# Will this change to a Trainium2 kernel pass its check?

The kernel runs 3 model parts in a row (fnetb, mingru, cerebras) on the 8 cores of one Trainium2 chip. It is written with Tile and Bass and kept as a source tree under src/, which a build step joins into one file. The check builds it, runs it in the instruction-level simulator with the race detector on, and compares the outputs with a reference. The source before the change passes.

## The change

~~~diff
--- a/src/cerebras/cache.py
+++ b/src/cerebras/cache.py
@@ -5,7 +5,7 @@
 FULL = 8
 KEY_CHUNKS = (8, 4)
 RAW = [("raw_key", 0), ("raw_key", 1), ("raw_key", 2), ("raw_key", 3), ("raw_val", 0), ("raw_val", 1), ("raw_val", 2),
-       ("raw_key", 0), ("raw_val", 0), ("raw_val", 1), ("raw_low", 0), ("raw_low", 1)]
+       ("raw_key", 0), ("raw_wa", 0), ("raw_wa", 1), ("raw_wa", 2), ("raw_wa", 3)]
 def one_head(env, source, shared):
     parity = env.consts.parity(env.nc.sync)
     if shared:
--- a/src/cerebras/plan.py
+++ b/src/cerebras/plan.py
@@ -6,7 +6,7 @@
     "keys_shared": ("key", 32768, [64, 128], BF16),
     "raw_key": ("key", 32768, [16, 128], BF16, 4),
     "raw_val": ("val", 36864, [16, 128], BF16, 3),
-    "raw_low": ("val", 12288, [16, 128], BF16, 2),
+    "raw_wa": ("wa", 18432, [16, 128], BF16, 4),
     "values": ("val", 0, [4, 4, 128], BF16, 12),
     "w_q": ("wa", 0, [BLOCKS, 256], BF16),
     "w_k": ("wa", 6144, [BLOCKS, 256], BF16),
--- a/src/fnetb/norm_a.py
+++ b/src/fnetb/norm_a.py
@@ -9,7 +9,7 @@
     with env.exchange.open(x1[:, OTHER, :]) as port:
         moments, rstd = mean_and_rstd(env, x, EPS)
         center(env, [normed[:, c * CHUNK : (c + 1) * CHUNK] for c in range(2)], x, moments, rstd)
-        for _ in range(3):
+        for _ in range(2):
             keep_columns(env)
         outs = [x1[:, OWN, m * P : (m + 1) * P] for m in range(BLOCKS)]
         turn_out(env, normed[:], outs, 0, "fnetb_g_a0", "fnetb_b_a0")
--- a/src/fnetb/norm_b.py
+++ b/src/fnetb/norm_b.py
@@ -1,6 +1,7 @@
 from src.common.env import ALU
 from src.common.halves import add_halves
 from src.common.norms import mean_and_rstd
+from src.common.vectors import keep_columns
 from src.fnetb.config import CHUNK, EPS
 def norm_b(env):
     nc = env.nc
@@ -10,5 +11,6 @@
     moments, rstd = mean_and_rstd(env, [total[:, c * CHUNK : (c + 1) * CHUNK] for c in range(2)], EPS)
     nc.vector.scalar_tensor_tensor(total[:], total[:], moments[:, 0:1], gain[:], ALU.subtract, ALU.mult)
     nc.vector.scalar_tensor_tensor(y[:], total[:], rstd[:], bias[:], ALU.mult, ALU.add)
+    keep_columns(env)
     env.put(y0=y)
 
--- a/src/schedule.py
+++ b/src/schedule.py
@@ -54,23 +54,23 @@
     ("c.load", values_in(5, 9)),
     ("f.columns", lambda env: spread_columns(env, 7, 0)),
     ("f.columns", lambda env: spread_columns(env, 2, 1)),
-    ("f.columns", lambda env: spread_columns(env, 3, 2)),
     ("f.norm_a", norm_a),
-    ("f.rows", fnetb_loads.spread_rows),
     ("table", table(ACT.Gelu_apprx_tanh)),
-    ("c.bias", cerebras_loads.pick_biases),
-    ("m.place", lambda env: env.consts.spread_place(7)),
     ("f.up", fnetb_block.up),
     ("f.down", fnetb_block.down),
+    ("f.rows", fnetb_loads.spread_rows),
+    ("m.place", lambda env: env.consts.spread_place(7)),
     ("table", table(ACT.Silu)),
-    ("c.keys", keys_turned(0, "aaa")),
+    ("c.keys", keys_turned(0, "aa")),
+    ("f.columns", lambda env: spread_columns(env, 3, 2)),
     ("f.norm_b", norm_b),
-    ("warm", warm(30, 1)),
+    ("warm", warm(8, 1)),
     ("m.norm_a", lambda env: mingru_norms.norm_a(env, None)),
     ("m.scans", scans_and_ends),
     ("m.side", side_branch),
     ("m.weigh", weigh_scans),
-    ("c.keys", keys_turned(3, "aaaaaa")),
+    ("c.keys", keys_turned(2, "aaaaaa")),
+    ("c.bias", cerebras_loads.pick_biases),
     ("warm", warm(10, 1)),
     ("m.start", start_states),
     ("c.load", keys_in(7, 8)),
@@ -79,24 +79,25 @@
     ("m.finish", finish_scans),
     ("m.out", out_proj),
     ("hold", hold("m.theirs")),
-    ("m.norm_m", lambda env: mingru_norms.norm_m(env, keys_turned(9, "aaa"))),
-    ("c.load", keys_in(10, 12)),
-    ("c.load", keys_in(8, 10)),
-    ("c.load", values_in(0, 3)),
-    ("c.load", cerebras_loads.load_up),
+    ("m.norm_m", lambda env: mingru_norms.norm_m(env, keys_turned(8, "aaaa"))),
+    ("c.load", keys_in(8, 12)),
+    ("c.load", values_in(0, 5)),
+    ("c.load", values_in(9, 11)),
     ("m.gate_up", mingru_block.gate_up),
     ("c.clear", clear_spread),
     ("m.down", mingru_block.down),
     ("c.clear", cerebras_norms.clear_slots),
-    ("c.keys", keys_turned(12, "adadada")),
+    ("c.keys", keys_turned(12, "aaaaaa")),
     ("c.hand_over", hand_over),
-    ("c.keys", keys_turned(19, "adada")),
+    ("c.keys", keys_turned(18, "dadada")),
     ("warm", warm(24)),
     ("c.norm_a", cerebras_norms.norm_a),
     ("hold", hold("x")),
-    ("c.load", values_in(9, 12)),
-    ("c.load", values_in(3, 5)),
+    ("c.load", values_in(11, 12)),
     ("c.load", cerebras_loads.load_out),
+    ("f.store", lambda env: store_tokens(env, 0, env.get("y0")[:])),
+    ("m.store", lambda env: store_tokens(env, 1, env.get("y1")[:])),
+    ("c.load", cerebras_loads.load_up),
     ("c.query", query_and_key),
     ("c.query", spread_query),
     ("c.new", new_scores),
@@ -119,8 +120,6 @@
     ("c.norm_m", cerebras_norms.norm_m),
     ("hold", hold("x2")),
     ("c.load", cerebras_loads.load_down),
-    ("f.store", lambda env: store_tokens(env, 0, env.get("y0")[:])),
-    ("m.store", lambda env: store_tokens(env, 1, env.get("y1")[:])),
     ("c.up", cerebras_block.up),
     ("c.down", cerebras_block.down),
     ("warm", warm(16)),
~~~

## Review

The change moves the raw buffers of the last four chunks in RAW from the val region into the wa region and reorders the schedule. What does src/schedule.py list, in order, and which functions does each entry name?

~~~text
$ cat -n src/schedule.py | sed -n '1,80p'
1	from src.cerebras import block as cerebras_block
2	from src.cerebras import loads as cerebras_loads
3	from src.cerebras import norms as cerebras_norms
4	from src.cerebras.cache import load_keys, load_values, turn_keys
5	from src.cerebras.hand_over import hand_over
6	from src.cerebras.mix import mix, weighted_sum
7	from src.cerebras.out_proj import out_proj as cerebras_out
8	from src.cerebras.qkv import query_and_key, value
9	from src.cerebras.scores import clear_spread, new_scores, scores, spread_query
10	from src.cerebras.softmax import softmax, spread_weights
11	from src.common.env import ACT
12	from src.common.outputs import store_columns, store_tokens
13	from src.common.tables import load_table, warm_up
14	from src.common.vectors import spread_columns
15	from src.fnetb import block as fnetb_block
16	from src.fnetb import loads as fnetb_loads
17	from src.fnetb.norm_a import norm_a
18	from src.fnetb.norm_b import norm_b
19	from src.fnetb.transform import mix_time, mix_width, turn_time
20	from src.mingru import block as mingru_block
21	from src.mingru import loads as mingru_loads
22	from src.mingru import norms as mingru_norms
23	from src.mingru.chain import scans_and_ends, start_states
24	from src.mingru.out_proj import out_proj
25	from src.mingru.recurrence import finish_scans, side_branch, weigh_scans
26	def keys_in(first, last):
27	    return lambda env: load_keys(env, range(first, last))
28	def keys_turned(first, engines):
29	    return lambda env: turn_keys(env, range(first, first + len(engines)), engines)
30	def values_in(first, last):
31	    return lambda env: load_values(env, range(first, last))
32	def hold(mark):
33	    return lambda env: env.stream.hold(mark)
34	def table(function):
35	    return lambda env: load_table(env, function)
36	def warm(products, bank=7):
37	    return lambda env: warm_up(env, products, bank)
38	STAGES = (
39	    ("f.load", fnetb_loads.load_transform),
40	    ("short", lambda env: env.stream.shorten()),
41	    ("f.load", fnetb_loads.load_up),
42	    ("f.load", fnetb_loads.load_down),
43	    ("m.load", mingru_loads.load_gates),
44	    ("warm", warm(36)),
45	    ("f.turn", turn_time),
46	    ("f.mix_time", mix_time),
47	    ("f.mix_width", mix_width),
48	    ("c.load", keys_in(0, 2)),
49	    ("m.load", mingru_loads.load_side_and_out),
50	    ("c.load", keys_in(2, 4)),
51	    ("m.load", mingru_loads.load_gate),
52	    ("c.load", keys_in(4, 7)),
53	    ("m.load", mingru_loads.load_up_and_down),
54	    ("c.load", values_in(5, 9)),
55	    ("f.columns", lambda env: spread_columns(env, 7, 0)),
56	    ("f.columns", lambda env: spread_columns(env, 2, 1)),
57	    ("f.columns", lambda env: spread_columns(env, 3, 2)),
58	    ("f.norm_a", norm_a),
59	    ("f.rows", fnetb_loads.spread_rows),
60	    ("table", table(ACT.Gelu_apprx_tanh)),
61	    ("c.bias", cerebras_loads.pick_biases),
62	    ("m.place", lambda env: env.consts.spread_place(7)),
63	    ("f.up", fnetb_block.up),
64	    ("f.down", fnetb_block.down),
65	    ("table", table(ACT.Silu)),
66	    ("c.keys", keys_turned(0, "aaa")),
67	    ("f.norm_b", norm_b),
68	    ("warm", warm(30, 1)),
69	    ("m.norm_a", lambda env: mingru_norms.norm_a(env, None)),
70	    ("m.scans", scans_and_ends),
71	    ("m.side", side_branch),
72	    ("m.weigh", weigh_scans),
73	    ("c.keys", keys_turned(3, "aaaaaa")),
74	    ("warm", warm(10, 1)),
75	    ("m.start", start_states),
76	    ("c.load", keys_in(7, 8)),
77	    ("c.load", cerebras_loads.load_q),
78	    ("c.load", cerebras_loads.load_kv),
79	    ("m.finish", finish_scans),
80	    ("m.out", out_proj),
~~~

The change ends with entries for stores and loads in the second half of the schedule. What stands in the rest of src/schedule.py after line 80?

~~~text
$ cat -n src/schedule.py | sed -n '81,150p'
81	    ("hold", hold("m.theirs")),
82	    ("m.norm_m", lambda env: mingru_norms.norm_m(env, keys_turned(9, "aaa"))),
83	    ("c.load", keys_in(10, 12)),
84	    ("c.load", keys_in(8, 10)),
85	    ("c.load", values_in(0, 3)),
86	    ("c.load", cerebras_loads.load_up),
87	    ("m.gate_up", mingru_block.gate_up),
88	    ("c.clear", clear_spread),
89	    ("m.down", mingru_block.down),
90	    ("c.clear", cerebras_norms.clear_slots),
91	    ("c.keys", keys_turned(12, "adadada")),
92	    ("c.hand_over", hand_over),
93	    ("c.keys", keys_turned(19, "adada")),
94	    ("warm", warm(24)),
95	    ("c.norm_a", cerebras_norms.norm_a),
96	    ("hold", hold("x")),
97	    ("c.load", values_in(9, 12)),
98	    ("c.load", values_in(3, 5)),
99	    ("c.load", cerebras_loads.load_out),
100	    ("c.query", query_and_key),
101	    ("c.query", spread_query),
102	    ("c.new", new_scores),
103	    ("table", table(ACT.Exp)),
104	    ("c.scores", lambda env: scores(env, 0)),
105	    ("c.scores", lambda env: scores(env, 1)),
106	    ("c.softmax", lambda env: softmax(env, 0)),
107	    ("c.value", value),
108	    ("c.softmax", lambda env: softmax(env, 1)),
109	    ("c.weights", lambda env: spread_weights(env, 0)),
110	    ("c.weights", lambda env: spread_weights(env, 1)),
111	    ("table", table(ACT.Gelu_apprx_tanh)),
112	    ("c.mix", lambda env: weighted_sum(env, 0)),
113	    ("c.mix", lambda env: weighted_sum(env, 1)),
114	    ("c.mix", mix),
115	    ("c.bias", cerebras_loads.spread_bias_down),
116	    ("warm", warm(28)),
117	    ("c.out", cerebras_out),
118	    ("warm", warm(50)),
119	    ("c.norm_m", cerebras_norms.norm_m),
120	    ("hold", hold("x2")),
121	    ("c.load", cerebras_loads.load_down),
122	    ("f.store", lambda env: store_tokens(env, 0, env.get("y0")[:])),
123	    ("m.store", lambda env: store_tokens(env, 1, env.get("y1")[:])),
124	    ("c.up", cerebras_block.up),
125	    ("c.down", cerebras_block.down),
126	    ("warm", warm(16)),
127	    ("c.sum", cerebras_block.finish),
128	    ("c.store", lambda env: store_columns(env, 2, env.get("y2")[:], env.arena.take("cerebras.box"))),
129	)
130	def run(env):
131	    with env.tc.manual_schedule():
132	        for name, stage in STAGES:
133	            with env.nc.named_scope(name):
134	                stage(env)
~~~

The change moves f.rows and m.place behind f.down, and m.place calls spread_place of env.consts. Which instructions does spread_place issue, and on which engines?

~~~text
$ cat -n src/common/consts.py | sed -n '1,78p'
1	import numpy as np
2	from concourse import bass
3	from concourse.masks import make_identity
4	from src.common.env import BF16, CORES, F32, P
5	from src.common.vectors import COLUMNS, CUTS, EARLY_ROWS, ROWS, count, load_vectors
6	BEFORE, NOT_BEFORE, ODD, EVEN = 0, 3, 6, 7
7	PLAN = {
8	    "ident": ("const", 0, [P], BF16),
9	    "ident32": ("const", 256, [P], F32),
10	    "ones": ("const", 768, [P], BF16),
11	    "place_row": ("const", 1024, [9], F32),
12	    "columns_0": ("const", 1088, [count(COLUMNS[: CUTS[1]])], F32),
13	    "columns_1": ("const", 1184, [count(COLUMNS[CUTS[1] : CUTS[2]])], F32),
14	    "columns_2": ("const", 1280, [count(COLUMNS[CUTS[2] :])], F32),
15	    "rows": ("const", 1536, [sum(n for _, n in ROWS)], BF16),
16	    "minus_half": ("const", 7520, [1], F32),
17	    "place_short": ("const", 7552, [9], BF16),
18	    "place": ("const", 7584, [9], F32),
19	    "column_rows_0": ("act", 6144, [P * count(COLUMNS[: CUTS[1]])], BF16),
20	    "column_rows_1": ("act", 18432, [P * count(COLUMNS[CUTS[1] : CUTS[2]])], BF16),
21	    "column_rows_2": ("wb", 16384, [P * count(COLUMNS[CUTS[2] :])], BF16),
22	    "heads": ("act", 29440, [P], BF16),
23	    "zeros": ("zero", 0, [192], BF16),
24	    "early_rows": ("wb", 30208, [sum(n for _, n in EARLY_ROWS)], BF16),
25	}
26	def place_table():
27	    rows = []
28	    for c in range(CORES):
29	        before = [float(q < c // 2) for q in range(3)]
30	        rows.append([*before, *(1.0 - b for b in before), float(c % 2), float(1 - c % 2), float(c % 2)])
31	    return np.array(rows, np.float32)
32	class Consts:
33	    def __init__(self, env):
34	        nc, arena = env.nc, env.arena
35	        self.env = env
36	        self.numbers = {engine: engine.partition_id() for engine in (nc.sync, nc.scalar, nc.vector)}
37	        self.ident32 = arena.take("const.ident32")
38	        make_identity(nc, self.ident32[:])
39	        self.ident = arena.take("const.ident")
40	        nc.vector.tensor_copy(self.ident[:], self.ident32[:])
41	        self.ones = arena.take("const.ones", parts=1)
42	        nc.vector.memset(self.ones[:], 1.0)
43	        self.minus_half = arena.take("const.minus_half")
44	        nc.vector.memset(self.minus_half[:], -0.5)
45	        self.load_place()
46	        self.vectors = load_vectors(env, nc.scalar)
47	        self.zeros = arena.take("const.zeros")
48	        nc.gpsimd.memset(self.zeros[:], 0.0)
49	    def column(self, name, block=0, n=1):
50	        columns, first, size = self.vectors.where[name]
51	        assert block + n <= size
52	        return columns[:, first + block : first + block + n]
53	    def row(self, name, first=0, n=None):
54	        rows, start, size = self.vectors.where[name]
55	        n = size - first if n is None else n
56	        return rows[:, start + first : start + first + n]
57	    def number(self, engine):
58	        return self.numbers[engine]
59	    def parity(self, engine):
60	        return self.number(engine) % 2
61	    def load_place(self):
62	        env = self.env
63	        table = env.nc.inline_tensor(place_table(), name="places")
64	        number = self.number(env.nc.scalar)
65	        self.x_own = env.arena.take("fnetb.x_own")
66	        self.place_row = env.arena.take("const.place_row", parts=1)
67	        sem = env.tc.alloc_semaphore("place")
68	        with env.tc.tile_critical(done={(sem, 32): [self.place_row[:], self.x_own[:]]}):
69	            env.nc.scalar.dma_start(out=self.x_own[:], in_=env.ins["fnetb_x"][bass.ds(number * P, P), :]).then_inc(sem, 16)
70	            env.nc.scalar.dma_start(out=self.place_row[:], in_=table[bass.ds(number, 1), :]).then_inc(sem, 16)
71	    def spread_place(self, bank):
72	        nc, arena = self.env.nc, self.env.arena
73	        short = arena.take("const.place_short", parts=1)
74	        nc.vector.tensor_copy(short[:], self.place_row[:])
75	        ps = arena.bank("place", bank, [9])
76	        nc.tensor.matmul(ps[:], self.ones[:], short[:], start=True, stop=True)
77	        self.place = arena.take("const.place")
78	        nc.vector.tensor_copy(self.place[:], ps[:])
~~~

The change adds keep_columns at the end of norm_b, imported from src/common/vectors.py. What does each keep_columns call consume, with which part and which bank or tile?

~~~text
$ cat -n src/common/vectors.py | sed -n '1,66p'
1	from types import SimpleNamespace
2	from src.common.env import ACT, BF16, P
3	from src.common.products import every
4	COLUMNS = (
5	    ("fnetb_g_a0", 6), ("fnetb_b_a0", 6), ("fnetb_b_m0up", 12),
6	    ("mingru_g_a", 6), ("mingru_b_u", 6), ("mingru_b_f", 6), ("mingru_g_m", 6),
7	    ("cerebras_g_a", 12), ("cerebras_b_a", 12),
8	    ("cerebras_g_m", 12), ("cerebras_b_m", 12), ("cerebras_b_up", 6),
9	)
10	ROWS = (
11	    ("fnetb_b_m0down", 768), ("mingru_b_o", 768), ("cerebras_b_o", 192), ("cerebras_b_v", 384), ("cerebras_b_down", 192),
12	)
13	HEADS = ("cerebras_b_q", "cerebras_b_k")
14	EARLY_ROWS = (("fnetb_g_b0", 768), ("fnetb_b_b0", 768))
15	CUTS = (0, 3, 7, len(COLUMNS))
16	def count(columns):
17	    return sum(n for _, n in columns)
18	def load_vectors(env, engine):
19	    ins, take = env.ins, env.arena.take
20	    where, loads, tiles = {}, [], []
21	    wide = [(name, n * P) for name, n in COLUMNS]
22	    parts = [(f"const.column_rows_{i}", wide[CUTS[i] : CUTS[i + 1]]) for i in range(3)]
23	    for tile, names in (("const.early_rows", EARLY_ROWS), *parts, ("const.rows", ROWS)):
24	        tile = take(tile, parts=1)
25	        tiles.append(tile)
26	        at = 0
27	        for name, n in names:
28	            loads.append((tile[:, at : at + n], ins[name].rearrange("(o n) -> o n", o=1)))
29	            where[name] = (tile, at, n)
30	            at += n
31	    heads = take("const.heads", parts=6)
32	    loads += [(heads[3 * i : 3 * i + 3, :], ins[name].rearrange("(h e) -> h e", e=P)) for i, name in enumerate(HEADS)]
33	    sem = env.tc.alloc_semaphore("vectors")
34	    with env.tc.tile_critical(done={(sem, 16 * len(loads)): [tile[:] for tile in (*tiles, heads)]}):
35	        for out, in_ in loads:
36	            engine.dma_start(out=out, in_=in_).then_inc(sem, 16)
37	    return SimpleNamespace(where=where, heads=heads, waiting=[])
38	def spread_columns(env, bank, part):
39	    v = env.consts.vectors
40	    first, last = CUTS[part : part + 2]
41	    sums = env.arena.bank("columns", bank, [count(COLUMNS[first:last])])
42	    tile = env.arena.take(f"const.columns_{part}")
43	    v.waiting.append((tile, sums))
44	    at = 0
45	    for name, n in COLUMNS[first:last]:
46	        row, begin, size = v.where[name]
47	        for k in range(n):
48	            env.nc.tensor.matmul(sums[:, at + k : at + k + 1], row[:, begin:][:, every(n, k, 0, size)], env.consts.ones[:, :1],
49	                                 start=True, stop=True)
50	        v.where[name] = (tile, at, n)
51	        at += n
52	def keep_columns(env):
53	    tile, sums = env.consts.vectors.waiting.pop(0)
54	    env.nc.vector.tensor_copy(tile[:], sums[:])
55	def turn_heads(env, bank):
56	    turned = env.arena.bank("heads", bank, [2, 3], dtype=BF16)
57	    env.nc.tensor.transpose(turned[:].rearrange("p v h -> p (v h)"), env.consts.vectors.heads[:], env.consts.ident[:6, :6])
58	    return turned
59	def spread_row(env, name, out, bank):
60	    nc = env.nc
61	    n = out.shape[1]
62	    step = 384 if n % 384 == 0 else n
63	    for first in range(0, n, step):
64	        ps = env.arena.bank("spread_row", bank, [step])
65	        nc.tensor.matmul(ps[:], env.consts.ones[:], env.consts.row(name, first, step), start=True, stop=True)
66	        nc.scalar.activation(out[:, first : first + step], ps[:], ACT.Copy)
~~~

The vectors file showed that the PSUM tile of spread_columns stays in its bank until keep_columns pops it. Which PSUM banks do the other stages take, so that a bank shared with a waiting sum can be seen?

~~~text
$ grep -rnE 'bank\(|turn_blocks\(|turn_out\(|spread_row\(|turn_heads\(|mean_and_rstd\(' src
src/common/halves.py:11:            ps = env.arena.bank("other", 2 + c)
src/common/halves.py:24:        ps = env.arena.bank("own", 4 + c)[:, :CHUNK]
src/common/arena.py:37:    def bank(self, name, bank, shape=(512,), dtype=F32, parts=P):
src/common/tables.py:5:    ps = env.arena.bank("warm", bank, [192])
src/common/consts.py:75:        ps = arena.bank("place", bank, [9])
src/common/vectors.py:41:    sums = env.arena.bank("columns", bank, [count(COLUMNS[first:last])])
src/common/vectors.py:55:def turn_heads(env, bank):
src/common/vectors.py:56:    turned = env.arena.bank("heads", bank, [2, 3], dtype=BF16)
src/common/vectors.py:59:def spread_row(env, name, out, bank):
src/common/vectors.py:64:        ps = env.arena.bank("spread_row", bank, [step])
src/common/turns.py:3:def turn_blocks(env, bank, blocks, name="turn"):
src/common/turns.py:5:    turned = env.arena.bank(name, bank, [len(blocks), rows], BF16)
src/common/turns.py:9:def turn_out(env, row, outs, bank, gain, bias=None):
src/common/turns.py:12:    turned = [env.arena.bank("turn", bank + i, [(blocks + 1) // 2, P], BF16) for i in range(2)]
src/common/norms.py:9:def mean_and_rstd(env, chunks, eps):
src/common/norms.py:35:    turn_out(env, normed, out, bank, gain)
src/fnetb/norm_a.py:10:        moments, rstd = mean_and_rstd(env, x, EPS)
src/fnetb/norm_a.py:15:        turn_out(env, normed[:], outs, 0, "fnetb_g_a0", "fnetb_b_a0")
src/fnetb/block.py:10:        ps = env.arena.bank("up", i % 4, [slots.stop - slots.start, P])
src/fnetb/loads.py:20:    spread_row(env, "fnetb_g_b0", gain, 5)
src/fnetb/loads.py:21:    spread_row(env, "fnetb_b_b0", bias, 6)
src/fnetb/norm_b.py:10:    moments, rstd = mean_and_rstd(env, [total[:, c * CHUNK : (c + 1) * CHUNK] for c in range(2)], EPS)
src/fnetb/transform.py:9:        ps = turn_blocks(env, i, [time[:, i, every(TIME_BLOCKS, k)] for k in range(TIME_BLOCKS)])
src/fnetb/transform.py:15:    sums = [env.arena.bank("mix", 2 + j, [2, 256]) for j in range(3)]
src/fnetb/transform.py:27:    outs = [env.arena.bank("width", 5 + c) for c in range(2)]
src/mingru/block.py:12:            ps.append(env.arena.bank("gate_up", bank, [slots.stop - slots.start, P]))
src/mingru/recurrence.py:8:    ps = env.arena.bank("project", bank, [slots.stop - slots.start, P])
src/cerebras/mix.py:9:    ps = env.arena.bank("mix", head, [P])
src/cerebras/mix.py:27:            t = turn_blocks(env, 6 + head, [out[:, head, :]])
src/cerebras/block.py:8:        ps = env.arena.bank("up", 2 + f % 2, [P])
src/cerebras/block.py:19:            ps = env.arena.bank("down", 4 + c)
src/cerebras/block.py:26:    ps = env.arena.bank("sum", 0, [COLS])
src/cerebras/cache.py:44:        turned = turn_blocks(env, 6 + group % 2, [raw[chunk][:, 8 * half + t, :] for t in range(8)], "keys")
src/cerebras/scores.py:15:    ps = env.arena.bank("scores", 2 + head, [P])
src/cerebras/scores.py:27:        ps = env.arena.bank("new", 6 + head, [P])
src/cerebras/out_proj.py:11:        ps = env.arena.bank("out", 0, [COLS])
src/cerebras/loads.py:27:    heads = turn_heads(env, 6)
src/cerebras/loads.py:36:    spread_row(env, "cerebras_b_down", tile, 7)
src/cerebras/softmax.py:23:    turned = env.arena.bank("weights", 4 + head, [4, P], BF16)
src/cerebras/qkv.py:6:    ps = env.arena.bank("project", bank, [P])
(44 lines in all)
~~~

Bank use showed halves.py takes banks 2 + c as other, and the change leaves columns part 2 in bank 3 until norm_b keeps it. Who takes bank 3 in halves.py?

~~~text
$ cat -n src/common/halves.py | sed -n '1,35p'
1	from src.common.env import ACT, ALU, P
2	CHUNK = 384
3	WIDTH = 2 * CHUNK
4	OWN, OTHER = 0, 1
5	def half_sums(env, mine, theirs, part, rest=None, mark=None):
6	    nc = env.nc
7	    mine, theirs = env.arena.take(mine), env.arena.take(theirs)
8	    cols = [slice(c * CHUNK, (c + 1) * CHUNK) for c in range(2)]
9	    with env.exchange.open(theirs[:]) as port:
10	        for c in range(2):
11	            ps = env.arena.bank("other", 2 + c)
12	            part(ps[:, :CHUNK], OTHER, cols[c])
13	            if c:
14	                nc.scalar.activation(mine[:, cols[c]], ps[:, :CHUNK], ACT.Copy)
15	            else:
16	                nc.vector.tensor_copy(mine[:, cols[c]], ps[:, :CHUNK])
17	        port.go(port.swap(mine[:]))
18	        port.receive(16)
19	    if mark:
20	        spot = env.arena.small("spot", [1])
21	        env.marks.set(mark, nc.gpsimd.tensor_copy(spot[:], theirs[:, 0:1]))
22	    own = []
23	    for c in range(2):
24	        ps = env.arena.bank("own", 4 + c)[:, :CHUNK]
25	        part(ps, OWN, cols[c])
26	        if rest:
27	            rest(ps, cols[c])
28	        own.append(ps)
29	    return own, theirs
30	def add_halves(env, own, theirs, out):
31	    added = []
32	    for c, ps in enumerate(own):
33	        cols = slice(c * CHUNK, (c + 1) * CHUNK)
34	        added.append(env.nc.vector.tensor_tensor(out[:, cols], ps, theirs[:, cols], ALU.add))
35	    return added[0]
~~~

The change adds keep_columns at the end of norm_b, and the bank list did not show what norm_b takes before it. Which instructions stand in norm_b.py before the moments, and on which engines?

~~~text
$ cat -n src/fnetb/norm_b.py | sed -n '1,13p'
1	from src.common.env import ALU
2	from src.common.halves import add_halves
3	from src.common.norms import mean_and_rstd
4	from src.fnetb.config import CHUNK, EPS
5	def norm_b(env):
6	    nc = env.nc
7	    (own, theirs), gain, bias = env.get("fnetb_sums", "fnetb_gain", "fnetb_bias")
8	    total, y = env.arena.take("fnetb.sum"), env.arena.take("fnetb.y")
9	    env.marks.set("f.sums", add_halves(env, own, theirs, total))
10	    moments, rstd = mean_and_rstd(env, [total[:, c * CHUNK : (c + 1) * CHUNK] for c in range(2)], EPS)
11	    nc.vector.scalar_tensor_tensor(total[:], total[:], moments[:, 0:1], gain[:], ALU.subtract, ALU.mult)
12	    nc.vector.scalar_tensor_tensor(y[:], total[:], rstd[:], bias[:], ALU.mult, ALU.add)
13	    env.put(y0=y)
~~~

The bank list showed that fnetb up takes banks i % 4; it did not show what fnetb down does. Where does down of src/fnetb/block.py take the halves, and at which point of the order?

~~~text
$ cat -n src/fnetb/block.py | sed -n '1,25p'
1	from src.common.env import ACT, P
2	from src.common.halves import OWN, half_sums
3	from src.common.products import accumulate, add_rows, add_to, every, own_first
4	from src.fnetb.config import BLOCKS, CHUNK, HIDDEN_BLOCKS, OWN_FIRST
5	def up(env):
6	    nc, c = env.nc, env.consts
7	    x1, w_up = env.get("x1", "fnetb_w_up")
8	    hidden = env.arena.take("fnetb.hidden")
9	    for i, (f, slots) in enumerate(own_first(HIDDEN_BLOCKS, OWN_FIRST)):
10	        ps = env.arena.bank("up", i % 4, [slots.stop - slots.start, P])
11	        accumulate(env, ps[:], [(w_up[k][:, every(HIDDEN_BLOCKS, f)], x1[:, slots, k * P : (k + 1) * P]) for k in range(BLOCKS)])
12	        done = nc.scalar.activation(hidden[:, f, slots, :], ps[:], ACT.Gelu_apprx_tanh, bias=c.column("fnetb_b_m0up", f))
13	        if i == OWN_FIRST:
14	            env.marks.set("x1", done)
15	    env.put(hidden=hidden)
16	def down(env):
17	    x1, hidden, w_down = env.get("x1", "hidden", "fnetb_w_down")
18	    def part(out, slot, cols):
19	        accumulate(env, out, [(hidden[:, f, slot, :], w_down[f][:, cols]) for f in range(HIDDEN_BLOCKS)])
20	    def rest(out, cols):
21	        parts = slice(cols.start // BLOCKS, cols.stop // BLOCKS)
22	        for k in range(BLOCKS):
23	            add_to(env, out[:, every(BLOCKS, k)], x1[parts, OWN, k * P : (k + 1) * P], env.consts.ident[parts, parts])
24	        add_rows(env, out, env.consts.row("fnetb_b_m0down", cols.start, CHUNK))
25	    env.put(fnetb_sums=half_sums(env, "fnetb.mine", "fnetb.theirs", part, rest))
~~~

own[1] of fnetb down lies in bank 5 until norm_b adds it, and f.rows now stands between. Does spread_rows take bank 5 with matmuls?

~~~text
$ cat -n src/fnetb/loads.py | sed -n '1,22p'
1	from src.common.env import P
2	from src.common.vectors import spread_row
3	def load_transform(env):
4	    take, ins, stream = env.arena.take, env.ins, env.stream
5	    time, x, width = take("fnetb.time"), env.arena.take_all("fnetb.x"), env.arena.take_all("fnetb.width")
6	    stream.load(time, [(time[:, i, :], ins[name][:, :]) for i, name in enumerate(("fnetb_cos_t", "fnetb_sin_t"))])
7	    rows = ins["fnetb_x"].rearrange("(p k) d -> p k d", p=P)
8	    for i, tile in enumerate(x):
9	        stream.load(tile, [(tile[:], rows[:, 2 * i : 2 * i + 2, :])])
10	    rows = [ins[name].rearrange("(p k) d -> p k d", p=P) for name in ("fnetb_cos_d", "fnetb_sin_d")]
11	    for i, tile in enumerate(width):
12	        stream.load(tile, [(tile[:, j], rows[j][:, 2 * i : 2 * i + 2, :]) for j in range(2)])
13	    env.put(time=time, x=x, width=width, x_own=env.consts.x_own)
14	def load_up(env):
15	    env.put(fnetb_w_up=env.stream.rows("fnetb.w_up", "fnetb_w_m0up"))
16	def load_down(env):
17	    env.put(fnetb_w_down=env.stream.rows("fnetb.w_down", "fnetb_w_m0down"))
18	def spread_rows(env):
19	    gain, bias = env.arena.take("fnetb.gain"), env.arena.take("fnetb.bias")
20	    spread_row(env, "fnetb_g_b0", gain, 5)
21	    spread_row(env, "fnetb_b_b0", bias, 6)
22	    env.put(fnetb_gain=gain, fnetb_bias=bias)
~~~

The read of own comes after the new tile in bank 5 is taken. What do the pages in docs say of tiles at a fixed offset and of their release?

~~~text
$ grep -rnE '[Dd]eadlock|offset=|[Rr]eleased?\b.*(tile|slot)|manual_schedule|cycle of' docs
(library or docs, not printed)
~~~

loads.py line 20 does take bank 5 and line 21 bank 6. The grep in docs pointed to trainium-docs/programming-models/02-tile.md lines 48, 62 and 206. What does the page say a first write over earlier tiles waits for?

~~~text
$ cat -n docs/trainium-docs/programming-models/02-tile.md | sed -n '44,68p'
(library or docs, not printed)
~~~

The grep in docs pointed to trainium-docs/programming-models/02-tile.md lines 184 and 206 on the written order. What does it say of the order in which the instructions of one engine go out?

~~~text
$ cat -n docs/trainium-docs/programming-models/02-tile.md | sed -n '182,210p'
(library or docs, not printed)
~~~

The Tile page (02-tile.md) says that, for tiles placed with offset=, the first write to one is held back until earlier-written tiles on its bytes are used for the last time, and that inside manual_schedule without engines= the instructions of each engine go out as written. Does the build find the cycle of bank 5, the place copy and add_halves?

## Verdict

1. The change moves f.rows and m.place behind f.down. Before, both stood ahead of f.up (schedule.py 59, 62), when no halves were waiting in PSUM.
2. half_sums (halves.py 23-28) leaves own[1] in bank 5; add_halves reads it on vector in norm_b (norm_b.py 9). spread_rows (fnetb/loads.py 20) now writes bank 5 on PE between the two. The Tile page makes that first write wait for own[1]'s last use, add_halves.
3. All engines keep written order (schedule.py 131). PE: the row matmuls of bank 5 (vectors.py 65), then the place matmul (consts.py 76). Vector: the copy of place (consts.py 78), then add_halves.
4. PE waits for add_halves; add_halves stands behind the place copy; the copy waits for the place matmul, which stands behind the rows on PE. This cycle weighs most and should fire.
5. Columns part 2 stays in bank 3 until norm_b, which takes no bank there.

Forecast: deadlock.

## The check

~~~text
tile_stack_fnetb_mingru_cerebras.py: 43 modules, 1458 lines
E   concourse.bass_interp.DeadlockException: Deadlock detected!
E   Tile mingru_w_up_55_481 (needed by I-5118, InstRemoteWaitInc from src/common/stream.py:18) is waiting for a slot of tag 'mingru_w_up_55' (without tag= or offset=, a tile's tag is its name) of pool 'arena' (bufs=1); live tiles on the bytes of that tag's free slots: const_column_rows_2_10_132.
E   Tile ps_spread_row_104_1158 (needed by I-1159, InstMatmult from src/common/vectors.py:65) is waiting for a slot of tag 'ps_spread_row_104' (without tag= or offset=, a tile's tag is its name) of pool 'banks' (bufs=1); live tiles on the bytes of that tag's free slots: ps_own_101_1135.
E   If tiles on the same bytes must be live at the same time, give one of them other bytes, for example with offset= or a larger ring window.
Core 0 deadlocked waiting for tile slot mingru_w_up_55_481 (space=SB, bytes=786432, tag=Some("mingru_w_up_55_arena_95")) in I-5118
Core 0 deadlocked waiting for tile slot ps_spread_row_104_1158 (space=PSUM, bytes=262144, tag=Some("ps_spread_row_104_banks_98")) in I-1159
(cores stuck: [0]; every core's waits and its program are in check.log)
1 failed
~~~

## Finding the cause

The build stopped with the slot of ps_spread_row_104 on the bytes of ps_own_101, and w_up on column_rows_2: the cycle stands. Which instructions of PE and vector does check.log show parked, and does it show one for the place copy or add_halves?

~~~text
$ grep -rnE 'consts.py:7|halves.py:34|vectors.py:(48|54|65)|norm_b.py|cache.py:51|turns.py' check.log
100:Core 0, ins I-1160, InstActivation from src/common/vectors.py:66 deadlocked waiting for instruction I-1159, InstMatmult from src/common/vectors.py:65 to complete in instruction I-1160
101:Core 0, ins I-1162, InstMatmult from src/common/vectors.py:65 deadlocked waiting for instruction I-1159, InstMatmult from src/common/vectors.py:65 to start in instruction I-1162
102:Core 0, ins I-1163, InstActivation from src/common/vectors.py:66 deadlocked waiting for instruction I-1162, InstMatmult from src/common/vectors.py:65 to complete in instruction I-1163
104:Core 0, ins I-1165, InstMatmult from src/common/vectors.py:65 deadlocked waiting for instruction I-1162, InstMatmult from src/common/vectors.py:65 to start in instruction I-1165
105:Core 0, ins I-1166, InstActivation from src/common/vectors.py:66 deadlocked waiting for instruction I-1165, InstMatmult from src/common/vectors.py:65 to complete in instruction I-1166
107:Core 0, ins I-1168, InstMatmult from src/common/vectors.py:65 deadlocked waiting for instruction I-1165, InstMatmult from src/common/vectors.py:65 to start in instruction I-1168
108:Core 0, ins I-1169, InstActivation from src/common/vectors.py:66 deadlocked waiting for instruction I-1168, InstMatmult from src/common/vectors.py:65 to complete in instruction I-1169
110:Core 0, ins I-1174, InstMatmult from src/common/consts.py:76 deadlocked waiting for instruction I-1168, InstMatmult from src/common/vectors.py:65 to start in instruction I-1174
111:Core 0, ins I-1176, InstTensorCopy from src/common/consts.py:78 deadlocked waiting for instruction I-1174, InstMatmult from src/common/consts.py:76 to complete in instruction I-1176
113:Core 0, ins I-1183, InstMatmult from src/common/turns.py:7 deadlocked waiting for instruction I-1168, InstMatmult from src/common/vectors.py:65 to start in instruction I-1183
114:Core 0, ins I-1183, InstMatmult from src/common/turns.py:7 deadlocked waiting for instruction I-1174, InstMatmult from src/common/consts.py:76 to start in instruction I-1183
115:Core 0, ins I-1184, InstMatmult from src/common/turns.py:7 deadlocked waiting for instruction I-1183, InstMatmult from src/common/turns.py:7 to start in instruction I-1184
116:Core 0, ins I-1185, InstMatmult from src/common/turns.py:7 deadlocked waiting for instruction I-1183, InstMatmult from src/common/turns.py:7 to start in instruction I-1185
117:Core 0, ins I-1185, InstMatmult from src/common/turns.py:7 deadlocked waiting for instruction I-1184, InstMatmult from src/common/turns.py:7 to start in instruction I-1185
118:Core 0, ins I-1186, InstMatmult from src/common/turns.py:7 deadlocked waiting for instruction I-1184, InstMatmult from src/common/turns.py:7 to start in instruction I-1186
119:Core 0, ins I-1186, InstMatmult from src/common/turns.py:7 deadlocked waiting for instruction I-1183, InstMatmult from src/common/turns.py:7 to start in instruction I-1186
[cut]
~~~

The build message named the row tile over own; the banks open for the rows at that point are to be chosen. Which banks does turn_out of src/common/turns.py take from its bank argument, and with which engines are they read?

~~~text
$ cat -n src/common/turns.py | sed -n '1,22p'
1	from src.common.env import ACT, ALU, BF16, P
2	from src.common.products import every
3	def turn_blocks(env, bank, blocks, name="turn"):
4	    rows = blocks[0].shape[0]
5	    turned = env.arena.bank(name, bank, [len(blocks), rows], BF16)
6	    for i, block in enumerate(blocks):
7	        env.nc.tensor.transpose(turned[:, i, :], block, env.consts.ident[:rows, :rows])
8	    return turned
9	def turn_out(env, row, outs, bank, gain, bias=None):
10	    nc, column = env.nc, env.consts.column
11	    blocks = len(outs)
12	    turned = [env.arena.bank("turn", bank + i, [(blocks + 1) // 2, P], BF16) for i in range(2)]
13	    for m, out in enumerate(outs):
14	        source = turned[m % 2][:, m // 2, :]
15	        nc.tensor.transpose(source, row[:, every(blocks, m)], env.consts.ident[:])
16	        scale, shift = column(gain, m), column(bias, m) if bias else None
17	        if m % 2:
18	            nc.scalar.activation(out, source, ACT.Identity, bias=shift if bias else 0.0, scale=scale)
19	        elif bias:
20	            nc.vector.tensor_scalar(out, source, scale, shift, ALU.mult, ALU.add)
21	        else:
22	            nc.vector.tensor_scalar(out, source, scale, None, ALU.mult)
~~~

The build message showed that the w_up load is parked on column_rows_2. What does the source of src/ show for the order at the start of the schedule now, from c.load of the keys to m.norm_a?

~~~text
$ grep -rnE '"(f\.[a-z_]+|m\.place|m\.load|m\.norm_a|c\.keys|warm|table|c\.load|c\.bias)", ' src/schedule.py
39:    ("f.load", fnetb_loads.load_transform),
41:    ("f.load", fnetb_loads.load_up),
42:    ("f.load", fnetb_loads.load_down),
43:    ("m.load", mingru_loads.load_gates),
44:    ("warm", warm(36)),
45:    ("f.turn", turn_time),
46:    ("f.mix_time", mix_time),
47:    ("f.mix_width", mix_width),
48:    ("c.load", keys_in(0, 2)),
49:    ("m.load", mingru_loads.load_side_and_out),
50:    ("c.load", keys_in(2, 4)),
51:    ("m.load", mingru_loads.load_gate),
52:    ("c.load", keys_in(4, 7)),
53:    ("m.load", mingru_loads.load_up_and_down),
54:    ("c.load", values_in(5, 9)),
55:    ("f.columns", lambda env: spread_columns(env, 7, 0)),
56:    ("f.columns", lambda env: spread_columns(env, 2, 1)),
57:    ("f.norm_a", norm_a),
58:    ("table", table(ACT.Gelu_apprx_tanh)),
59:    ("f.up", fnetb_block.up),
60:    ("f.down", fnetb_block.down),
61:    ("f.rows", fnetb_loads.spread_rows),
62:    ("m.place", lambda env: env.consts.spread_place(7)),
63:    ("table", table(ACT.Silu)),
64:    ("c.keys", keys_turned(0, "aa")),
65:    ("f.columns", lambda env: spread_columns(env, 3, 2)),
66:    ("f.norm_b", norm_b),
67:    ("warm", warm(8, 1)),
68:    ("m.norm_a", lambda env: mingru_norms.norm_a(env, None)),
72:    ("c.keys", keys_turned(2, "aaaaaa")),
73:    ("c.bias", cerebras_loads.pick_biases),
74:    ("warm", warm(10, 1)),
76:    ("c.load", keys_in(7, 8)),
77:    ("c.load", cerebras_loads.load_q),
78:    ("c.load", cerebras_loads.load_kv),
83:    ("c.load", keys_in(8, 12)),
84:    ("c.load", values_in(0, 5)),
85:    ("c.load", values_in(9, 11)),
90:    ("c.keys", keys_turned(12, "aaaaaa")),
92:    ("c.keys", keys_turned(18, "dadada")),
(52 lines in all)
~~~

The log showed the place matmul behind the rows on PE, and the place copy waiting for it; the lines printed did not reach add_halves. Does check.log show the additions of halves.py line 34 waiting for the place copy I-1176, which would close the cycle?

~~~text
$ grep -rnE 'halves.py:34 deadlocked waiting.*(I-1176|halves|copy)' check.log
1623:Core 0, ins I-1262, InstTensorTensor from src/common/halves.py:34 deadlocked waiting for instruction I-1176, InstTensorCopy from src/common/consts.py:78 to start in instruction I-1262
1624:Core 0, ins I-1263, InstTensorTensor from src/common/halves.py:34 deadlocked waiting for instruction I-1262, InstTensorTensor from src/common/halves.py:34 to start in instruction I-1263
3400:Core 0, ins I-2463, InstTensorTensor from src/common/halves.py:34 deadlocked waiting for instruction I-2303, InstTensorCopy from src/common/halves.py:16 to start in instruction I-2463
3401:Core 0, ins I-2463, InstTensorTensor from src/common/halves.py:34 deadlocked waiting for instruction I-1262, InstTensorTensor from src/common/halves.py:34 to start in instruction I-2463
3404:Core 0, ins I-2464, InstTensorTensor from src/common/halves.py:34 deadlocked waiting for instruction I-2463, InstTensorTensor from src/common/halves.py:34 to start in instruction I-2464
5313:Core 0, ins I-3380, InstTensorTensor from src/common/halves.py:34 deadlocked waiting for instruction I-2463, InstTensorTensor from src/common/halves.py:34 to complete in instruction I-3380
5315:Core 0, ins I-3381, InstTensorTensor from src/common/halves.py:34 deadlocked waiting for instruction I-2464, InstTensorTensor from src/common/halves.py:34 to complete in instruction I-3381
5319:Core 0, ins I-3381, InstTensorTensor from src/common/halves.py:34 deadlocked waiting for instruction I-3380, InstTensorTensor from src/common/halves.py:34 to start in instruction I-3381
~~~

The log shows add_halves I-1262 waiting for the place copy I-1176 to start, so the cycle is closed on its lines. The gain row leaves bank 5 for bank 0, which fnetb up last used at i % 4. Does the kernel build, run and agree with the reference then?

The build names the row tile ps_spread_row_104 waiting for ps_own_101. The change moved f.rows behind f.down in schedule.py. half_sums leaves own[1] in bank 5 (halves.py 24), and spread_rows writes bank 5 on PE (fnetb/loads.py 20, vectors.py 65) before norm_b has read it. The row matmul I-1159 waits for the last use of own[1] by add_halves. The second addition I-1263 waits for the first, I-1262, to start; that waits on vector for the place copy I-1176; the copy waits for the place matmul I-1174, which stands on PE behind the row matmuls. The w_up load is parked as a consequence: column_rows_2 is read by spread_columns(3, 2), further back on PE.

~~~diff
--- a/src/fnetb/loads.py
+++ b/src/fnetb/loads.py
@@ -17,7 +17,7 @@
     env.put(fnetb_w_down=env.stream.rows("fnetb.w_down", "fnetb_w_m0down"))
 def spread_rows(env):
     gain, bias = env.arena.take("fnetb.gain"), env.arena.take("fnetb.bias")
-    spread_row(env, "fnetb_g_b0", gain, 5)
+    spread_row(env, "fnetb_g_b0", gain, 0)
     spread_row(env, "fnetb_b_b0", bias, 6)
     env.put(fnetb_gain=gain, fnetb_bias=bias)
 
~~~

The build likely passes this point: bank 0 holds only sums of fnetb up, which ACT has read, so PE reaches the place matmul and spread_columns(3, 2), which frees column_rows_2 for w_up. The check likely passes.

~~~text
tile_stack_fnetb_mingru_cerebras.py: 43 modules, 1458 lines
Relative error of output 0 in the simulator: 3.581e-03
Relative error of output 1 in the simulator: 6.006e-03
Relative error of output 2 in the simulator: 7.166e-03
1 passed
~~~

## Why

By then half_sums had left own[1] in PSUM bank 5, and spread_rows (src/fnetb/loads.py) was to write the gain row there ahead of add_halves in norm_b. The build stopped: ps_spread_row_104, needed by I-1159, waited for bytes on which ps_own_101 was live. check.log shows the rest: add_halves (I-1262) waited for the place copy to start, that copy for the place matmul, and that matmul for the row matmuls to start. With the gain row moved to bank 0 and nothing else altered, the check passed; no run moved m.place alone. The gain row in bank 5 held with f.rows and m.place ahead of f.up and failed with both between f.down and f.norm_b, where bank 0 held.

Read before the verdict: src/schedule.py:1-80, src/schedule.py:81-150, src/common/consts.py:1-78, src/common/vectors.py:1-66, src/common/halves.py:1-35, src/fnetb/norm_b.py:1-13, src/fnetb/block.py:1-25, src/fnetb/loads.py:1-22, docs/trainium-docs/programming-models/02-tile.md:44-68, docs/trainium-docs/programming-models/02-tile.md:182-210.
